# Will this change to a Trainium2 kernel pass its check?

The kernel runs 3 model parts in a row (bertl, olmo1, exaone) on the 8 cores of one Trainium2 chip. It is written with Tile and Bass and kept as a source tree under src/, which a build step joins into one file. The check builds it, runs it in the instruction-level simulator with the race detector on, and compares the outputs with a reference. The source before the change passes.

## The change

~~~diff
--- a/src/bertl/ffn.py
+++ b/src/bertl/ffn.py
@@ -3,7 +3,7 @@
 from src.common import norms
 from src.common.banks import emptied, hold, keep_warm, turn, work
 from src.common.exchange import PAIR, to_peer
-from src.common.kit import ACT, ALU
+from src.common.kit import ACT, ALU, copy
 from src.common.stream import fetched, rows_view, slot
 def up(k, who):
     x = k.t[("h1", "h1_peer")[who]]
@@ -58,8 +58,7 @@
         engine = (k.act, k.dve)[z]
         engine.wait_ge(k.ready[b], r + 1)
         dst, src = k.t["y_part"][:, 4 * z : 4 * z + 4, :], k.bank[b][:, : 4 * TOK].rearrange("p (m c) -> p m c", m=4)
-        copy = k.act.copy(dst, src) if z == 0 else k.dve.tensor_copy(dst, src)
-        copy.then_inc(k.free[b])
+        copy(k, engine, dst, src).then_inc(k.free[b])
         k.pool.wait_ge(k.free[b], r + 1)
     to_peer(k, k.t["y_peer"][:].rearrange("p m c -> p (m c)"), k.t["y_part"][:].rearrange("p m c -> p (m c)"), "r_b_y")
     k.dve.wait_ge(k.sem("b_x1n"), 8)
--- a/src/bertl/plan.py
+++ b/src/bertl/plan.py
@@ -10,8 +10,7 @@
 T_ATT = T_OWN + 1
 T_NEXT = T_ATT + 12
 T_DOWN = T_NEXT + 3
-T_KEYS = T_DOWN + 2
-T_ROWS = T_KEYS + 4
+T_ROWS = T_DOWN + 2
 T_END = T_ROWS + 1
 L_MIX = 0
 L_NORM_A = L_MIX + 2
--- a/src/common/kit.py
+++ b/src/common/kit.py
@@ -14,6 +14,8 @@
         if name not in self.named:
             self.named[name] = self.tc.alloc_semaphore(name, fresh=name.startswith("r_"))
         return self.named[name]
+def copy(k, engine, out, src):
+    return k.act.copy(out, src) if engine is k.act else k.dve.tensor_copy(out, src)
 def over_tiles(ap, n):
     p, f = ap.shape
     return ap.unsqueeze(1).to_broadcast([p, n, f])
--- a/src/exaone/final.py
+++ b/src/exaone/final.py
@@ -1,5 +1,5 @@
 from src.common.banks import emptied, half_words, turn
-from src.common.kit import ALU
+from src.common.kit import ALU, copy
 from src.exaone.config import GM
 from src.exaone.project_out import normed
 from src.order import base
@@ -19,8 +19,7 @@
         engine = (k.act, k.dve)[z]
         engine.wait_ge(k.ready[b], r + 1)
         out, src = k.t["y2_rows"][:, z * 1024 : z * 1024 + 1024], half_words(k, b)[:16, :]
-        copy = k.act.copy(out, src) if z == 0 else k.dve.tensor_copy(out, src)
-        copy.then_inc(k.free[b])
+        copy(k, engine, out, src).then_inc(k.free[b])
     for z in range(2):
         k.pool.wait_ge(*emptied(k, turn, base("fin_rows", ring=1) + z))
     k.pool.sem_inc(k.sem("y2_done"), 1)
--- a/src/exaone/keys.py
+++ b/src/exaone/keys.py
@@ -1,28 +1,19 @@
-from src.bertl import plan as first
 from src.common.banks import half_words, turn
+from src.common.kit import copy
 from src.common.stream import fetched, slot
 from src.olmo1 import plan as before
 from src.order import base
-def early(k, j):
-    transposes(k, j, first.T_KEYS + j - 4)
-    if j == 4:
-        k.act.wait_ge(k.sem("pair_sent"), 32)
-    copy(k, j, first.T_KEYS + j - 4, k.act)
 def run(k, j):
-    transposes(k, j, base("keys", j, ring=1))
-    copy(k, j, base("keys", j, ring=1), (k.act, k.dve)[j % 2])
-def transposes(k, j, u):
-    b, r = turn(u)
+    b, r = turn(base("keys", j, ring=1))
     s = slot(k, before.N_KEYS + j // 4).rearrange("p (b a d) -> p b a d", b=8, a=8)
     fetched(k, k.pe, before.N_KEYS + j // 4)
     k.pe.wait_ge(k.free[b], r)
-    for half in range(2):
-        for a in range(8):
-            last = k.pe.transpose(half_words(k, b)[half * 64 : half * 64 + 64, a * 128 : a * 128 + 128], s[:, j % 4 * 2 + half, a, :], k.tab["ident"])
+    for a in range(8):
+        for half in range(2):
+            out = half_words(k, b)[half * 64 : half * 64 + 64, a * 128 : a * 128 + 128]
+            last = k.pe.transpose(out, s[:, j % 4 * 2 + half, a, :], k.tab["ident"])
     last.then_inc(k.ready[b])
-def copy(k, j, u, engine):
-    b, r = turn(u)
+    engine = (k.act, k.dve)[j % 2]
     engine.wait_ge(k.ready[b], r + 1)
-    done = k.act.copy(k.t["kt"][:, j, :], half_words(k, b)) if engine is k.act else k.dve.tensor_copy(k.t["kt"][:, j, :], half_words(k, b))
-    done.then_inc(k.free[b])
+    copy(k, engine, k.t["kt"][:, j, :], half_words(k, b)).then_inc(k.free[b])
 
--- a/src/exaone/loads.py
+++ b/src/exaone/loads.py
@@ -1,4 +1,3 @@
-from src.bertl import plan as early
 from src.common.banks import filled, turn
 from src.common.constants import fetch_rows
 from src.common.stream import Load, block, slot
@@ -15,7 +14,7 @@
         out.append(Load([(v[:, :4], src[:, :4]), (v[:, 4:], src[:, 4:])], release[z]))
     return out
 def keys(k):
-    return cache(k, before.N_KEYS, tensors(k)["k_past"], [filled(k, turn, base("keys", 3, ring=1)), filled(k, turn, early.T_KEYS + 3)])
+    return cache(k, before.N_KEYS, tensors(k)["k_past"], [filled(k, turn, base("keys", j, ring=1)) for j in (3, 7)])
 def weight_loads(k):
     w = tensors(k)
     out = [block(k, plan.N_Q, w["w_q"], 16, 256, None)]
--- a/src/olmo1/attention.py
+++ b/src/olmo1/attention.py
@@ -1,5 +1,5 @@
 from src.common.banks import emptied, filled, half_words, hold, turn, work
-from src.common.kit import ACT, ALU, X
+from src.common.kit import ACT, ALU, X, copy
 from src.olmo1.qkv import AT
 from src.order import base
 FIRST = [0, 512, 896, 1152]
@@ -42,8 +42,8 @@
     for a in range(t + 1):
         at = FIRST[a] + (t - a) * 128
         dst, src = k.t["pt2"][:, j, at : at + 128], out[:, a * 128 : a * 128 + 128]
-        copy = k.act.copy(dst, src) if j == 0 else k.dve.tensor_copy(dst, src)
-    copy.then_inc(k.free[b])
+        done = copy(k, engine, dst, src)
+    done.then_inc(k.free[b])
 def mix(k, half, j):
     b, r = hold(base("mix", half, j, ring=2))
     for t in (2 * half, 2 * half + 1):
--- a/src/olmo1/down.py
+++ b/src/olmo1/down.py
@@ -1,4 +1,5 @@
 from src.common.banks import emptied, work
+from src.common.kit import copy
 from src.common.exchange import CREDIT, SENT, scatter
 from src.common.stream import fetched, rows_view, slot
 from src.olmo1 import plan
@@ -19,8 +20,7 @@
     if t >= 1 and n < 2:
         engine.wait_ge(k.sem(f"o_sent{t - 1}"), 16)
     dst = k.t["part"][:, n * 512 : n * 512 + 512]
-    copy = k.act.copy(dst, k.bank[b]) if n % 2 == 0 else k.dve.tensor_copy(dst, k.bank[b])
-    copy.then_inc(k.free[b])
+    copy(k, engine, dst, k.bank[b]).then_inc(k.free[b])
     if n == 3:
         send(k, t)
 def send(k, t):
--- a/src/olmo1/fold.py
+++ b/src/olmo1/fold.py
@@ -1,5 +1,5 @@
 from src.common.banks import emptied, turn, work
-from src.common.kit import ALU
+from src.common.kit import ALU, copy
 from src.common.stream import fetched, rows_view, slot
 from src.olmo1 import plan
 from src.olmo1.config import GA
@@ -24,8 +24,7 @@
             engine = (k.act, k.dve)[i % 2]
             engine.wait_ge(k.ready[b], r + 1)
             dst, src = w[:, 2 * i : 2 * i + 2, :], k.bank[b].rearrange("p (a n) -> p a n", a=2)
-            copy = k.act.copy(dst, src) if i % 2 == 0 else k.dve.tensor_copy(dst, src)
-            copy.then_inc(k.free[b])
+            copy(k, engine, dst, src).then_inc(k.free[b])
 def ready(k, engine, z):
     for i in range(4):
         engine.wait_ge(*emptied(k, work, plan.W_FOLD + 4 * z + i))
--- a/src/olmo1/oproj.py
+++ b/src/olmo1/oproj.py
@@ -1,6 +1,6 @@
 from src.common.banks import emptied, hold, work
 from src.common.exchange import ARRIVED, scatter
-from src.common.kit import ALU
+from src.common.kit import ALU, copy
 from src.common.stream import fetched, rows_view, slot
 from src.olmo1 import plan
 from src.order import base
@@ -15,13 +15,12 @@
     for j in range(2):
         mm = k.pe.matmul(k.bank[b], k.t["mix2"][:, j, t * 128 : t * 128 + 128], w[:, j, n * 512 : n * 512 + 512], start=j == 0, stop=j == 1)
     mm.then_inc(k.ready[b])
-    engine = (k.act, k.dve, k.act, k.act)[n]
+    engine = (k.act, k.dve)[n % 2]
     engine.wait_ge(k.ready[b], r + 1)
     if t >= 2 and n < 2:
         engine.wait_ge(k.sem(f"o_mid_sent{t - 2}"), 16)
     dst = k.t[f"part_o{t % 2}"][:, n * 512 : n * 512 + 512]
-    copy = k.act.copy(dst, k.bank[b]) if n != 1 else k.dve.tensor_copy(dst, k.bank[b])
-    copy.then_inc(k.free[b])
+    copy(k, engine, dst, k.bank[b]).then_inc(k.free[b])
     if n == 3:
         send(k, t)
 def send(k, t):
--- a/src/order.py
+++ b/src/order.py
@@ -10,8 +10,8 @@
     return out + [("mix", 1, 0), ("mix", 1, 1)]
 def ops(t):
     return [("op", t, n) for n in range(4)]
-MIDDLE = attention() + ops(2) + ops(3) + [("sum", 0), ("sum", 1), ("mean", 0), ("scale", 0)]
-MIDDLE += [("sum", 2), ("sum", 3), ("mean", 1), ("keys", 0), ("keys", 1), ("scale", 1), ("keys", 2), ("keys", 3)]
+MIDDLE = attention() + ops(2) + ops(3) + [("sum", 0), ("keys", 4), ("sum", 1), ("mean", 0), ("keys", 5), ("scale", 0), ("keys", 6), ("sum", 2), ("sum", 3), ("mean", 1)]
+MIDDLE += [("keys", 7), ("scale", 1)] + [("keys", j) for j in range(4)]
 G = [[(z, 1, i) for z in ("gate", "up")] for i in range(8)]
 D = [[("down", t, n) for n in range(4)] for t in range(4)]
 LAST = [(z, 0, i) for i in range(8) for z in ("gate", "up")] + D[0] + D[1] + [("red", 0), ("hand_over",), *G[0], ("rows", 0), *G[1], G[2][0]]
--- a/src/schedule.py
+++ b/src/schedule.py
@@ -104,8 +104,6 @@
         b_ffn.up(k, who)
     for who in (PEER, OWN):
         b_ffn.down(k, who)
-    for j in range(4, 8):
-        e_keys.early(k, j)
     b_norm_m.run(k)
 def olmo1(k):
     o_handoff.run(k)
~~~

## Review

The diff moves keys 4 to 7 from the early turns of src/bertl/plan.py into MIDDLE of src/order.py, so turn numbers, engine order and releases all shift. This look at src/order.py asks how base computes a turn from a name, and in which places MIDDLE is consumed.

~~~text
$ cat -n src/order.py | sed -n '1,70p'
1	from src.olmo1 import plan
2	def attention():
3	    ops = [("op", t, n) for t in range(2) for n in range(4)]
4	    out = []
5	    for i in range(13):
6	        out += [("scores", i)] * (i < 8) + [("weigh", i - 1)] * (1 <= i < 9) + [("turned", i - 3)] * (3 <= i < 11)
7	        if i == 8:
8	            out += [("mix", 0, 0), ("mix", 0, 1)]
9	        out += ops[2 * (i - 9) : 2 * (i - 8)] if i > 8 else []
10	    return out + [("mix", 1, 0), ("mix", 1, 1)]
11	def ops(t):
12	    return [("op", t, n) for n in range(4)]
13	MIDDLE = attention() + ops(2) + ops(3) + [("sum", 0), ("sum", 1), ("mean", 0), ("scale", 0)]
14	MIDDLE += [("sum", 2), ("sum", 3), ("mean", 1), ("keys", 0), ("keys", 1), ("scale", 1), ("keys", 2), ("keys", 3)]
15	G = [[(z, 1, i) for z in ("gate", "up")] for i in range(8)]
16	D = [[("down", t, n) for n in range(4)] for t in range(4)]
17	LAST = [(z, 0, i) for i in range(8) for z in ("gate", "up")] + D[0] + D[1] + [("red", 0), ("hand_over",), *G[0], ("rows", 0), *G[1], G[2][0]]
18	LAST += [("project",), G[2][1], ("head_norm",), G[3][0], ("rotate",), G[3][1], ("score",), G[4][0], ("red", 1), G[4][1], ("weights",), ("rows", 1), ("mix3",)]
19	LAST += [*G[5], ("mixed",), ("o3",), *G[6], *G[7], D[2][0], ("x31",), D[2][1], ("x31_norm",), *D[2][2:], ("gu3",), D[3][0], ("d3",), *D[3][1:]]
20	LAST += [("red", 2), ("rows", 2), ("fin",), ("fin_norm",), ("red", 3), ("rows", 3), ("fin_rows",)]
21	ORDER = MIDDLE + LAST
22	USES = {"scores": (1, 0, 0), "weigh": (0, 0, 0), "turned": (0, 1, 0), "mix": (0, 0, 1), "op": (1, 0, 0), "sum": (1, 0, 0), "mean": (0, 0, 1), "scale": (0, 0, 1)}
23	USES |= {"keys": (0, 1, 0), "gate": (1, 0, 0), "up": (0, 0, 0), "down": (1, 0, 0), "red": (1, 0, 0), "rows": (0, 1, 0), "hand_over": (0, 0, 0)}
24	USES |= {"project": (2, 0, 0), "head_norm": (1, 0, 0), "rotate": (1, 0, 0), "score": (1, 0, 2), "weights": (0, 1, 0), "mix3": (2, 0, 0), "mixed": (1, 0, 0)}
25	USES |= {"o3": (1, 0, 0), "x31": (1, 0, 0), "x31_norm": (1, 0, 0), "gu3": (1, 0, 0), "d3": (1, 0, 0), "fin": (1, 0, 0), "fin_norm": (1, 0, 0), "fin_rows": (0, 2, 0)}
26	BASE = {}
27	_at = (plan.W_END, plan.T_END, plan.L_END)
28	for _step in ORDER:
29	    BASE[_step] = _at
30	    _at = tuple(x + y for x, y in zip(_at, USES[_step[0]]))
31	def base(*step, ring=0):
32	    return BASE[step][ring]
~~~

Lines 23 and 27 to 32 of src/order.py show that each keys step takes one turn of the middle ring, counted from plan.T_END in list order; they do not show every consumer of MIDDLE. The keys hunk imports half_words and turn from src.common.banks. This look asks how that file maps turns to banks and counts, and who increments the free semaphores.

~~~text
$ cat -n src/common/banks.py | sed -n '1,60p'
1	from src.common.kit import BF, F32
2	WORK, TURN, HOLD = (0, 1, 2, 3), (4, 5), (6, 7)
3	def work(u):
4	    return WORK[u % 4], u // 4
5	def turn(u):
6	    return TURN[u % 2], u // 2
7	def hold(u):
8	    return HOLD[u % 2], u // 2
9	def place(k):
10	    k.psum = k.nc.alloc_psum_tensor("psum", [128, 4096], F32)
11	    k.bank = [k.psum[:, b * 512 : b * 512 + 512] for b in range(8)]
12	    k.ready = [k.sem(f"ready{b}") for b in range(8)]
13	    k.free = [k.sem(f"free{b}") for b in range(8)]
14	def half_words(k, b):
15	    return k.bank[b].bitcast(BF)
16	def keep_warm(k, b, n):
17	    for _ in range(n):
18	        k.pe.matmul(k.bank[b], k.tab["ident"], k.t["tab"][:, :512], start=True, stop=True)
19	def filled(k, ring, u):
20	    b, r = ring(u)
21	    return k.ready[b], r + 1
22	def emptied(k, ring, u):
23	    b, r = ring(u)
24	    return k.free[b], r + 1
~~~

Lines 5 to 6 and 19 to 24 of src/common/banks.py alternate turns over banks 4 and 5 with counts of u // 2. Hazards now open: a turn user left with old numbers, key loads released too late or too early, a late kt write, and fetch order. This look asks who uses these names across src/.

~~~text
$ grep -rnE 'turn\(|filled\(|T_[A-Z]+|N_KEYS|"kt"|pair_sent|MIDDLE|ORDER|e_keys' src
src/olmo1/trig.py:4:    b, r = turn(plan.T_TRIG)
src/olmo1/trig.py:13:    k.dve.wait_ge(*filled(k, turn, plan.T_TRIG))
src/olmo1/reduce.py:16:        k.pool.wait_ge(*filled(k, work, base("red", t)))
src/olmo1/reduce.py:22:    b, r = turn(for_this)
src/olmo1/reduce.py:30:    k.dve.wait_ge(*filled(k, turn, for_this))
src/olmo1/plan.py:4:QKV_ORDER = "q0 k0 rq0 q1 rk0 k1 rq1 v0 rk1 v1 v2 v3".split()
src/olmo1/plan.py:5:W_END = W_QKV + len(QKV_ORDER)
src/olmo1/plan.py:6:T_VEC = before.T_NEXT
src/olmo1/plan.py:7:T_TRIG = T_VEC + 1
src/olmo1/plan.py:8:T_END = before.T_END
src/olmo1/plan.py:12:N_KEYS = N_QKV + 3
src/olmo1/plan.py:13:N_O = N_KEYS + 2
src/olmo1/fold.py:7:    k.dve.wait_ge(*emptied(k, turn, plan.T_VEC))
src/olmo1/attention.py:21:        k.act.wait_ge(*filled(k, turn, base("turned", u - 4, ring=1)))
src/olmo1/attention.py:33:    b, r = turn(base("turned", u, ring=1))
src/olmo1/loads.py:8:    used = [filled(k, work, plan.W_QKV + plan.QKV_ORDER.index(n)) for n in ("q1", "k1", "v3")]
src/olmo1/loads.py:11:    out.append(block(k, plan.N_O, w["w_o"], 2, 2048, filled(k, work, base("op", 3, 3))))
src/olmo1/loads.py:14:            out.append(block(k, plan.N_GU + 2 * q + z, w[n][:, q * 256 : q * 256 + 256], 16, 256, filled(k, work, base("gate", 1, 2 * q + 1))))
src/olmo1/loads.py:16:        out.append(block(k, plan.N_DOWN + i, w["w_down"][i * 256 : i * 256 + 256, :], 2, 2048, filled(k, work, base("down", 3, 3))))
src/olmo1/qkv.py:8:AT = {n: plan.W_QKV + i for i, n in enumerate(plan.QKV_ORDER)}
src/olmo1/qkv.py:18:    k.dve.wait_ge(*emptied(k, turn, plan.T_TRIG))
src/olmo1/qkv.py:19:    for name in plan.QKV_ORDER:
src/olmo1/qkv.py:37:    k.dve.wait_ge(*filled(k, work, AT[name]))
src/olmo1/qkv.py:39:        k.dve.wait_ge(*filled(k, work, AT["r" + PAIRS[i - 2]]))
src/olmo1/qkv.py:48:    k.act.wait_ge(*filled(k, work, AT["r" + pair]))
src/olmo1/qkv.py:60:    k.act.wait_ge(*filled(k, work, AT[f"v{t}"]))
src/bertl/rows.py:5:    b, r = turn(plan.T_ROWS)
src/bertl/rows.py:15:    b, r = turn(plan.T_ROWS)
src/bertl/turn_x.py:6:        b, r = turn(plan.T_X + t)
src/bertl/turn_x.py:22:    b, r = turn(plan.T_OWN)
src/bertl/turn_x.py:29:    k.dve.wait_ge(*filled(k, turn, plan.T_OWN))
src/bertl/turn_x.py:33:        engine.wait_ge(*emptied(k, turn, plan.T_X + t))
src/bertl/plan.py:7:T_X = 0
src/bertl/plan.py:8:T_VEC = T_X + 3
src/bertl/plan.py:9:T_OWN = T_VEC + 1
src/bertl/plan.py:10:T_ATT = T_OWN + 1
src/bertl/plan.py:11:T_NEXT = T_ATT + 12
src/bertl/plan.py:12:T_DOWN = T_NEXT + 3
src/bertl/plan.py:13:T_KEYS = T_DOWN + 2
src/bertl/plan.py:14:T_ROWS = T_KEYS + 4
(102 lines in all)
~~~

That list was cut at 40 of 102 lines, so the users are not complete; it shows turn users in src/olmo1/attention.py, at lines 21 and 33. A diff hunk there replaces the j test with engine. This look asks which engine turned selects and waits on, and how the pt2 readers are ordered against both.

~~~text
$ cat -n src/olmo1/attention.py | sed -n '1,80p'
1	from src.common.banks import emptied, filled, half_words, hold, turn, work
2	from src.common.kit import ACT, ALU, X
3	from src.olmo1.qkv import AT
4	from src.order import base
5	FIRST = [0, 512, 896, 1152]
6	def scores(k, u):
7	    if u == 0:
8	        for n in ("rq0", "rk0", "rq1", "rk1", "v3"):
9	            k.pe.wait_ge(*emptied(k, work, AT[n]))
10	    t, j = u // 2, u % 2
11	    n = t * 128 + 128
12	    b, r = work(base("scores", u))
13	    ps = k.bank[b]
14	    k.pe.wait_ge(k.free[b], r)
15	    k.pe.matmul(ps[:, :n], k.t["q2"][:, j, t * 128 : n], k.t["k2"][:, j, :n], start=True, stop=False)
16	    k.pe.matmul(ps[:, n - 128 : n], k.tab["ident"], k.tab["causal"], start=False, stop=True).then_inc(k.ready[b])
17	    k.dve.wait_ge(k.ready[b], r + 1)
18	    k.dve.tensor_reduce(k.t["stat2"][:, 0, u : u + 1], ps[:, :n], X, ALU.max, negate=True).then_inc(k.sem("o_max"))
19	    k.act.wait_ge(k.sem("o_max"), u + 1)
20	    if u >= 4:
21	        k.act.wait_ge(*filled(k, turn, base("turned", u - 4, ring=1)))
22	    stat = k.t["stat2"]
23	    k.act.activation(k.t["p2"][:, u % 4, :n], ps[:, :n], ACT.Exp, bias=stat[:, 0, u : u + 1], accum_out=stat[:, 1, u : u + 1]).then_inc(k.free[b])
24	def weigh(k, u):
25	    n, stat = u // 2 * 128 + 128, k.t["stat2"]
26	    k.dve.wait_ge(*emptied(k, work, base("scores", u)))
27	    k.dve.reciprocal(stat[:, 2, u : u + 1], stat[:, 1, u : u + 1]).then_inc(k.sem("o_inv"))
28	    k.dve.wait_ge(k.sem("o_inv"), u + 1)
29	    p = k.t["p2"][:, u % 4, :n]
30	    k.dve.tensor_scalar(p, p, stat[:, 2, u : u + 1], None, ALU.mult).then_inc(k.sem("o_weighed"))
31	def turned(k, u):
32	    t, j = u // 2, u % 2
33	    b, r = turn(base("turned", u, ring=1))
34	    out = half_words(k, b)
35	    k.pe.wait_ge(k.sem("o_weighed"), u + 1)
36	    k.pe.wait_ge(k.free[b], r)
37	    for a in range(t + 1):
38	        last = k.pe.transpose(out[:, a * 128 : a * 128 + 128], k.t["p2"][:, u % 4, a * 128 : a * 128 + 128], k.tab["ident"])
39	    last.then_inc(k.ready[b])
40	    engine = (k.act, k.dve)[j]
41	    engine.wait_ge(k.ready[b], r + 1)
42	    for a in range(t + 1):
43	        at = FIRST[a] + (t - a) * 128
44	        dst, src = k.t["pt2"][:, j, at : at + 128], out[:, a * 128 : a * 128 + 128]
45	        copy = k.act.copy(dst, src) if j == 0 else k.dve.tensor_copy(dst, src)
46	    copy.then_inc(k.free[b])
47	def mix(k, half, j):
48	    b, r = hold(base("mix", half, j, ring=2))
49	    for t in (2 * half, 2 * half + 1):
50	        k.pe.wait_ge(*emptied(k, turn, base("turned", 2 * t + j, ring=1)))
51	    k.pe.wait_ge(k.free[b], r)
52	    last = 2 * half + 1
53	    for a in range(last + 1):
54	        skip = 128 if a == last else 0
55	        at = FIRST[a] + half * 256 - a * 128
56	        mm = k.pe.matmul(k.bank[b][:, skip:256], k.t["v2"][:, a, j * 128 : j * 128 + 128], k.t["pt2"][:, j, at + skip : at + 256], start=a == 0, stop=a == last)
57	    mm.then_inc(k.ready[b])
58	    k.act.wait_ge(k.ready[b], r + 1)
59	    k.act.copy(k.t["mix2"][:, j, half * 256 : half * 256 + 256], k.bank[b][:, :256]).then_inc(k.free[b])
~~~

The cut list printed no line of src/exaone/keys.py, which is known here only from the diff, while src/schedule.py holds the removed early loop. This look at src/schedule.py asks where MIDDLE steps are dispatched and on what position the engines meet key 4 to key 7 now.

~~~text
$ cat -n src/schedule.py | sed -n '60,139p'
60	    kin = {n: arena.kin(k, n) for n in ends}
61	    for name, tensor in k.t.items():
62	        end = ends.get(name) or next((ends[n] for n in kin if name in kin[n]), (k.sem("end"), 1))
63	        done.setdefault(end, []).append(tensor[:])
64	    return done
65	def body(k, pid):
66	    constants.fetch(k)
67	    constants.fetch_rows(k, k.act, k.t["b_raw"], [b_tensors(k)[n] for n in B_VECTORS], "b_vec_in")
68	    k.pool.wait_ge(k.sem("full1"), 32)
69	    constants.fetch_rows(k, k.pool, k.t["o_raw"], [o_tensors(k)[n] for n in ("g_a", "g_m")], "o_vec_in")
70	    o_loads.fetch_small(k)
71	    e_loads.fetch_small(k)
72	    loads = b_loads.weight_loads(k) + o_loads.weight_loads(k, e_loads.keys(k)) + e_loads.weight_loads(k)
73	    stream_loads(k, loads, pid)
74	    bertl(k)
75	    olmo1(k)
76	    for step in ORDER:
77	        STEPS[step[0]](k, *step[1:])
78	    end(k)
79	def stream_loads(k, loads, pid):
80	    b_loads.fetch_block_rows(k, pid)
81	    stream.issue(k, loads, 0, 2)
82	    b_loads.fetch_own_rows(k, pid)
83	    stream.issue(k, loads, 2, 8)
84	    for arrival, first, last in (("r_b_mix", 8, 21), ("r_o_n", 21, 26), ("r_o_h1", 26, len(loads))):
85	        k.sp.wait_ge(k.sem(arrival), ARRIVED)
86	        stream.issue(k, loads, first, last)
87	def bertl(k):
88	    constants.make(k)
89	    b_turn_x.block_positions(k)
90	    b_qkv.project_qk(k)
91	    constants.to_columns(k, k.t["b_raw"], k.t["b_vec"], VEC_ROWS, "b_vec_in", 160, b_plan.T_VEC)
92	    b_qkv.project_v(k)
93	    b_qkv.copy_out(k)
94	    b_turn_x.own_positions(k)
95	    b_attention.run(k)
96	    b_oproj.exchange(k)
97	    constants.to_columns(k, k.t["o_raw"], k.t["o_vec"], 32, "o_vec_in", 32, o_plan.T_VEC)
98	    o_trig.run(k)
99	    e_setup.run(k)
100	    b_oproj.run(k)
101	    b_norm_a.run(k)
102	    o_fold.diagonals(k)
103	    for who in (OWN, PEER):
104	        b_ffn.up(k, who)
105	    for who in (PEER, OWN):
106	        b_ffn.down(k, who)
107	    for j in range(4, 8):
108	        e_keys.early(k, j)
109	    b_norm_m.run(k)
110	def olmo1(k):
111	    o_handoff.run(k)
112	    b_rows.run(k)
113	    o_fold.run(k)
114	    o_qkv.run(k)
115	    b_rows.send(k)
116	STEPS = {"scores": o_attention.scores, "weigh": o_attention.weigh, "turned": o_attention.turned, "mix": o_attention.mix, "op": o_oproj.run}
117	STEPS |= {"sum": o_oproj.add_up, "mean": o_norm_m.mean, "scale": o_norm_m.scale, "keys": e_keys.run}
118	STEPS |= {"gate": o_gate_up.gate, "up": o_gate_up.up, "down": o_down.run, "red": o_reduce.run, "rows": o_reduce.rows}
119	STEPS |= {"hand_over": e_query.hand_over, "project": e_query.project, "head_norm": e_query.head_norm, "rotate": e_query.rotate}
120	STEPS |= {"score": e_softmax.score, "weights": e_softmax.weights, "mix3": e_values.mix, "mixed": e_values.mixed}
121	STEPS |= {"o3": e_out.attention_part, "x31": e_out.sum_attention, "x31_norm": e_out.after_attention, "gu3": e_ffn.run}
122	STEPS |= {"d3": e_out.ffn_part, "fin": e_out.sum_ffn, "fin_norm": e_final.run, "fin_rows": e_final.rows}
123	def end(k):
124	    k.pool.wait_ge(k.sem("sent"), SENT + 16 * 3)
125	    k.pool.wait_ge(k.sem("credits_out"), 32)
126	    for t in range(4):
127	        k.pool.wait_ge(k.sem(f"o_mid_sent{t}"), 16)
128	        k.pool.wait_ge(k.sem(f"o_sent{t}"), 16)
129	    k.pool.wait_ge(k.sem("pair_sent"), 32)
130	    rows_sent(k, 1 + 4 * 4)
131	    k.pool.sem_inc(k.sem("end"), 1)
~~~

Line 40 of src/olmo1/attention.py gives ACT for j 0 and DVE for j 1, the old choice, so that hazard closes; lines 76 and 77 of src/schedule.py dispatch ORDER after bertl and olmo1. The removed early copy made ACT wait for pair_sent. This look asks where kt, its neighbours and pair_sent are placed, incremented and awaited.

~~~text
$ grep -rnE '"kt"|\bkt\b|pair_sent|y_part|y_peer|h1_peer|part_o[0-3]?' src
src/olmo1/oproj.py:22:    dst = k.t[f"part_o{t % 2}"][:, n * 512 : n * 512 + 512]
src/olmo1/oproj.py:30:    scatter(k, k.t[f"recv_o{t}"][:], k.t[f"part_o{t % 2}"][:], f"r_o_mid{t}", "R (S c) f -> S (R c) f", sent=f"o_mid_sent{t}")
src/bertl/ffn.py:9:    x = k.t[("h1", "h1_peer")[who]]
src/bertl/ffn.py:35:    to_peer(k, k.t["h1_peer"][:].rearrange("p m c -> p (m c)"), k.t["h1"][:].rearrange("p m c -> p (m c)"), "r_b_h1")
src/bertl/ffn.py:60:        dst, src = k.t["y_part"][:, 4 * z : 4 * z + 4, :], k.bank[b][:, : 4 * TOK].rearrange("p (m c) -> p m c", m=4)
src/bertl/ffn.py:64:    to_peer(k, k.t["y_peer"][:].rearrange("p m c -> p (m c)"), k.t["y_part"][:].rearrange("p m c -> p (m c)"), "r_b_y")
src/bertl/ffn.py:67:    k.dve.tensor_tensor(k.t["x1n"][:], k.t["x1n"][:], k.t["y_peer"][:], ALU.add).then_inc(k.sem("b_x1n"))
src/schedule.py:129:    k.pool.wait_ge(k.sem("pair_sent"), 32)
src/common/arena.py:49:    "h1_peer": (10752, [128, 8, 96], BF),
src/common/arena.py:50:    "y_peer": (12288, [128, 8, 96], BF),
src/common/arena.py:51:    "y_part": (68608, [128, 8, 96], BF),
src/common/arena.py:72:    "part_o0": (16384, [128, 2048], BF),
src/common/arena.py:73:    "part_o1": (8192, [128, 2048], BF),
src/common/arena.py:95:    "kt": (61440, [128, 8, 1024], BF),
src/common/exchange.py:22:        k.pool.remote_dma(out, src, remote_sem=k.sem(arrival), local_sem=k.sem("pair_sent"), pid=peer.peer_pid, routing_id=peer.peer_routing_id,
src/exaone/softmax.py:20:                mm = k.pe.matmul(k.bank[b][32 * g : 32 * g + 32, :], q, k.t["kt"][:, 2 * g + jj, z * 512 : z * 512 + 512], start=jj == 0, stop=jj == 1)
src/exaone/keys.py:9:        k.act.wait_ge(k.sem("pair_sent"), 32)
src/exaone/keys.py:26:    done = k.act.copy(k.t["kt"][:, j, :], half_words(k, b)) if engine is k.act else k.dve.tensor_copy(k.t["kt"][:, j, :], half_words(k, b))
~~~

The grep gives the complete pair_sent waits: src/schedule.py:129 and removed src/exaone/keys.py:9. src/common/arena.py puts kt at 61440, 2048 bytes per j, so slot 3 starts at 67584, slot 4 at 69632; y_part starts at 68608, 1536 bytes long, overlapping both. Which other tiles lie in 61440 to 77824, and how are overlaps ordered?

~~~text
$ cat -n src/common/arena.py | sed -n '1,80p'
1	from src.common.kit import BF, F32
2	SLOTS, SLOT = 15, 8192
3	CONST, RING = 0, 11264
4	WORK = RING + SLOTS * SLOT
5	END = WORK + 78592
6	SIZE = {BF: 2, F32: 4}
7	CONSTANTS = {
8	    "tab": (0, [128, 560], BF),
9	    "ones_f": (1248, [128, 128], F32),
10	    "ones_h": (1760, [128, 2, 128], BF),
11	    "eps": (2272, [128, 2], F32),
12	    "b_vec": (2304, [128, 70], F32),
13	    "b_raw": (2656, [70, 128], BF),
14	    "scaled_bq": (2912, [128, 2], F32),
15	    "y0": (3072, [128, 8, 96], BF),
16	    "rows_mine0": (6656, [128, 2, 512], BF),
17	    "prod": (3072, [64, 4, 8, 4], F32),
18	    "y0_rows": (4608, [96, 1024], BF),
19	    "trig": (6656, [128, 2, 512], BF),
20	    "o_vec": (8704, [128, 32], F32),
21	    "e_vec": (8832, [128, 32], F32),
22	    "e_gain": (8960, [128, 2], F32),
23	    "turn": (8992, [128, 3, 128], F32),
24	    "mean64": (10528, [128, 128], F32),
25	    "hid3": (11040, [128, 4, 16], BF),
26	    "one_col": (11168, [128, 1], F32),
27	}
28	BERTL = {
29	    "tab_f": (53248, [128, 560], F32),
30	    "xb": (0, [128, 3, 1024], BF),
31	    "xo": (8704, [96, 1024], BF),
32	    "xt": (10752, [128, 8, 384], BF),
33	    "xot": (16896, [128, 8, 96], BF),
34	    "q": (18432, [128, 2, 384], BF),
35	    "k": (19968, [128, 2, 384], BF),
36	    "v": (21504, [128, 3, 256], BF),
37	    "p": (23040, [128, 4, 384], BF),
38	    "pt0": (26112, [128, 2, 3, 384], BF),
39	    "pt1": (53248, [128, 2, 3, 384], BF),
40	    "stat": (30720, [128, 3, 12], F32),
41	    "mix": (30880, [128, 8, 2, 3, 16], BF),
42	    "mixr": (32416, [128, 8, 96], BF),
43	    "x1": (33952, [128, 8, 96], F32),
44	    "sq": (37024, [128, 8, 96], BF),
45	    "rstd": (38560, [128, 2, 96], F32),
46	    "h1": (39328, [128, 8, 96], BF),
47	    "x1n": (40864, [128, 8, 96], F32),
48	    "hid": (43936, [128, 2, 16, 96], BF),
49	    "h1_peer": (10752, [128, 8, 96], BF),
50	    "y_peer": (12288, [128, 8, 96], BF),
51	    "y_part": (68608, [128, 8, 96], BF),
52	    "y": (50080, [128, 8, 96], F32),
53	}
54	OLMO1 = {
55	    "nt": (0, [128, 8, 8, 64], BF),
56	    "nord": (8192, [128, 8, 512], BF),
57	    "ab": (16384, [128, 2, 2, 512], BF),
58	    "diag_g": (18432, [128, 16, 128], BF),
59	    "q2": (20480, [128, 2, 512], BF),
60	    "k2": (22528, [128, 2, 512], BF),
61	    "v2": (24576, [128, 4, 256], BF),
62	    "p2": (26624, [128, 4, 512], BF),
63	    "pt2": (30720, [128, 2, 1280], BF),
64	    "n0": (53248, [128, 8, 64], F32),
65	    "n0_sq": (55296, [128, 8, 64], BF),
66	    "nb": (56320, [128, 8, 64], BF),
67	    "root2": (50176, [128, 2, 64], F32),
68	    "o_raw": (57856, [32, 128], BF),
69	    "trig_raw": (58112, [128, 2, 4, 2, 64], BF),
70	    "fsum": (60416, [128, 2, 96], F32),
71	    "stat2": (50688, [128, 3, 8], F32),
72	    "part_o0": (16384, [128, 2048], BF),
73	    "part_o1": (8192, [128, 2048], BF),
74	    "recv_o0": (39936, [128, 2048], BF),
75	    "recv_o1": (44032, [128, 2048], BF),
76	    "recv_o2": (61440, [128, 2048], BF),
77	    "recv_o3": (65536, [128, 2048], BF),
78	    "ht0": (0, [128, 8, 16, 32], BF),
79	    "ht1": (8192, [128, 8, 16, 32], BF),
80	    "hid2": (16384, [128, 8, 256], BF),
~~~

Lines 76 and 77 of src/common/arena.py show recv_o2 and recv_o3 ending at 69632, below kt slot 4; slot 4 meets the last 512 bytes of y_part. The printed half leaves the other tiles and the ordering unknown. This look reads the rest: who else lies from 69632 up, and does arena order overlapping tiles by itself?

~~~text
$ cat -n src/common/arena.py | sed -n '80,159p'
80	    "hid2": (16384, [128, 8, 256], BF),
81	    "gate": (20480, [128, 2, 256], F32),
82	    "recv": (22528, [128, 2, 2048], BF),
83	    "part": (30720, [128, 2048], BF),
84	    "x2": (35840, [128, 16, 64], F32),
85	    "c2": (53248, [128, 2, 16, 32], F32),
86	    "sq2": (57344, [128, 2, 16, 32], BF),
87	    "hb": (59392, [128, 2, 16, 32], BF),
88	    "mix2": (48128, [128, 2, 512], BF),
89	    "rows_mine1": (8192, [128, 2, 512], BF),
90	    "y1t": (51200, [128, 4, 16, 16], BF),
91	    "rows0": (53248, [128, 2048], BF),
92	    "rows1": (57344, [128, 2048], BF),
93	    "rows2": (0, [128, 2048], BF),
94	    "rows3": (4096, [128, 2048], BF),
95	    "kt": (61440, [128, 8, 1024], BF),
96	    "ones_g": (77824, [128, 128], F32),
97	}
98	EXAONE = {
99	    "dup": (61440, [128, 2, 3, 128], F32),
100	    "cs_raw": (64512, [1, 2, 32], BF),
101	    "cs": (64640, [1, 2, 128], F32),
102	    "e_raw": (65664, [32, 128], BF),
103	    "gain_raw": (65920, [2, 2, 64], BF),
104	    "turn_sin": (66176, [128, 3, 128], F32),
105	    "x3e": (39936, [128, 8, 256], BF),
106	    "o3e": (44032, [128, 8, 256], BF),
107	    "qf": (48128, [128, 3, 16], F32),
108	    "qf_sq": (48320, [128, 48], F32),
109	    "root3": (48512, [128, 2, 48], F32),
110	    "qr": (48896, [128, 5, 16], BF),
111	    "qp": (49056, [128, 4, 2, 8, 4], BF),
112	    "stat3": (50688, [128, 8], F32),
113	    "vn": (51072, [16, 64], BF),
114	    "d3e": (61440, [128, 8, 256], BF),
115	    "p3": (65536, [128, 1024], BF),
116	    "pt3": (67584, [128, 8, 128], BF),
117	    "diag": (69632, [128, 4, 64], F32),
118	    "mix3": (72704, [128, 64], F32),
119	    "mix3e": (72960, [128, 4, 64], BF),
120	    "mt3": (73472, [128, 2, 16], BF),
121	    "sq3": (73536, [128, 16, 16], F32),
122	    "part3": (74560, [128, 16], F32),
123	    "t3": (74624, [128, 16, 16], F32),
124	    "x31": (75648, [128, 16, 16], F32),
125	    "x31b": (76672, [128, 16, 16], BF),
126	    "o3m": (77184, [128, 256], BF),
127	    "d3m": (65536, [128, 256], BF),
128	    "y2": (66048, [128, 16, 16], BF),
129	    "y2_rows": (68608, [16, 2048], BF),
130	    "gate3": (78336, [128, 4, 16], F32),
131	    "one_row": (67712, [1, 128], F32),
132	}
133	def kin(k, name):
134	    found, todo = {name}, [name]
135	    while todo:
136	        lo, hi = k.span[todo.pop()]
137	        todo += (new := {n for n, (a, b) in k.span.items() if a < hi and lo < b} - found)
138	        found |= new
139	    return found
140	def place(k):
141	    nc = k.nc
142	    base = (nc.sbuf_base + 31) // 32 * 32
143	    slab = nc.alloc_sbuf_tensor("slab", [128, END // 4], F32)
144	    areas = [(CONST, RING, CONSTANTS), (WORK, END, BERTL), (WORK, END, OLMO1), (WORK, END, EXAONE)]
145	    areas.append((RING, WORK, {f"slot{i}": (i * SLOT, [128, SLOT // 2], BF) for i in range(SLOTS)}))
146	    for start, end, plan in areas:
147	        for name, (at, shape, dtype) in plan.items():
148	            size = SIZE[dtype]
149	            for n in shape[1:]:
150	                size *= n
151	            assert start + at + size <= end, name
152	            k.span[name] = (start + at, start + at + size)
153	            k.t[name] = nc.alloc_sbuf_tensor_at(name, shape, dtype, offset=base + start + at)
~~~

Lines 117 to 132 of src/common/arena.py and 133 to 153 show placement at fixed offsets without any wait of its own, so ordering of kt slot 4 against y_part must come from engines. The diff also moves op n=3 from ACT to DVE. This look at src/olmo1/oproj.py asks which n the send awaits and where recv_o2, recv_o3 are read.

~~~text
$ cat -n src/olmo1/oproj.py | sed -n '1,60p'
1	from src.common.banks import emptied, hold, work
2	from src.common.exchange import ARRIVED, scatter
3	from src.common.kit import ALU
4	from src.common.stream import fetched, rows_view, slot
5	from src.olmo1 import plan
6	from src.order import base
7	def run(k, t, n):
8	    b, r = work(base("op", t, n))
9	    if n == 0:
10	        fetched(k, k.pe, plan.N_O)
11	        for j in range(2):
12	            k.pe.wait_ge(*emptied(k, hold, base("mix", t // 2, j, ring=2)))
13	    k.pe.wait_ge(k.free[b], r)
14	    w = rows_view(slot(k, plan.N_O), 2, 2048)
15	    for j in range(2):
16	        mm = k.pe.matmul(k.bank[b], k.t["mix2"][:, j, t * 128 : t * 128 + 128], w[:, j, n * 512 : n * 512 + 512], start=j == 0, stop=j == 1)
17	    mm.then_inc(k.ready[b])
18	    engine = (k.act, k.dve, k.act, k.act)[n]
19	    engine.wait_ge(k.ready[b], r + 1)
20	    if t >= 2 and n < 2:
21	        engine.wait_ge(k.sem(f"o_mid_sent{t - 2}"), 16)
22	    dst = k.t[f"part_o{t % 2}"][:, n * 512 : n * 512 + 512]
23	    copy = k.act.copy(dst, k.bank[b]) if n != 1 else k.dve.tensor_copy(dst, k.bank[b])
24	    copy.then_inc(k.free[b])
25	    if n == 3:
26	        send(k, t)
27	def send(k, t):
28	    for n in range(4):
29	        k.pool.wait_ge(*emptied(k, work, base("op", t, n)))
30	    scatter(k, k.t[f"recv_o{t}"][:], k.t[f"part_o{t % 2}"][:], f"r_o_mid{t}", "R (S c) f -> S (R c) f", sent=f"o_mid_sent{t}")
31	def add_up(k, t):
32	    b, r = work(base("sum", t))
33	    k.pe.wait_ge(k.sem(f"r_o_mid{t}"), ARRIVED)
34	    k.pe.wait_ge(k.free[b], r)
35	    for m in range(16):
36	        mm = k.pe.matmul(k.bank[b][:, m * 16 : m * 16 + 16], k.t[f"recv_o{t}"][:, m * 128 : m * 128 + 128], k.tab["sum16"], start=True, stop=True)
37	    mm.then_inc(k.ready[b])
38	    k.dve.wait_ge(k.ready[b], r + 1)
39	    ps = k.bank[b][:, :256].rearrange("p (z m c) -> p z m c", z=2, m=8)
40	    res = k.t["y0"][:, :, 32 + t * 16 : 48 + t * 16].unsqueeze(1).to_broadcast([128, 2, 8, 16])
41	    k.dve.tensor_tensor(k.t["x2"][:, :, t * 16 : t * 16 + 16].rearrange("p (z m) c -> p z m c", z=2), ps, res, ALU.add).then_inc(k.free[b])
~~~

Lines 28 and 29 of src/olmo1/oproj.py await every n, closing the n=3 engine move for the send; line 33 makes PE await r_o_mid0 before key 4, leaving the pair send as the open read. Which steps lead from r_b_y to o_mid, and does keep_warm or another T_ROWS or T_DOWN user write turn banks 4 or 5 there?

~~~text
$ grep -rnE 'keep_warm\(|T_ROWS|T_DOWN|"r_b_y"|"r_b_h1"|"r_o_n"|"r_o_h1"|ARRIVED|local_sem|b_x1n' src
src/olmo1/norm_m.py:3:from src.common.exchange import ARRIVED, gather
src/olmo1/norm_m.py:25:    k.pool.wait_ge(*((k.sem("o_mid_sent3"), 16) if half == 0 else (k.sem("r_o_h0"), ARRIVED)))
src/olmo1/reduce.py:2:from src.common.exchange import ARRIVED, give_credit, to_rank0
src/olmo1/reduce.py:7:    k.pe.wait_ge(k.sem(f"r_o_part{t}"), ARRIVED)
src/olmo1/handoff.py:21:    gather(k, k.t["nt"][:].rearrange("p s m c -> p s (m c)"), k.t["nb"][:].rearrange("p m c -> p (m c)"), "r_o_n", "R p f -> S p R f")
src/olmo1/qkv.py:2:from src.common.exchange import ARRIVED
src/olmo1/qkv.py:14:    k.pe.wait_ge(k.sem("r_o_n"), ARRIVED)
src/olmo1/qkv.py:17:    k.dve.wait_ge(k.sem("r_o_n"), ARRIVED)
src/olmo1/gate_up.py:2:from src.common.exchange import ARRIVED
src/olmo1/gate_up.py:11:        k.pe.wait_ge(k.sem(f"r_o_h{half}"), ARRIVED)
src/olmo1/oproj.py:2:from src.common.exchange import ARRIVED, scatter
src/olmo1/oproj.py:33:    k.pe.wait_ge(k.sem(f"r_o_mid{t}"), ARRIVED)
src/bertl/norm_a.py:22:        k.pool.tensor_scalar(k.t["x1n"][:, m, :], x1[:, m, :], g, b, ALU.mult, ALU.add).then_inc(k.sem("b_x1n"))
src/bertl/rows.py:3:from src.common.exchange import ARRIVED, to_rank0
src/bertl/rows.py:5:    b, r = turn(plan.T_ROWS)
src/bertl/rows.py:15:    b, r = turn(plan.T_ROWS)
src/bertl/rows.py:17:    k.pool.wait_ge(k.sem("r_o_n"), ARRIVED)
src/bertl/turn_x.py:8:        keep_warm(k, b, (6, 2, 2)[t])
src/bertl/plan.py:12:T_DOWN = T_NEXT + 3
src/bertl/plan.py:13:T_KEYS = T_DOWN + 2
src/bertl/plan.py:14:T_ROWS = T_KEYS + 4
src/bertl/plan.py:15:T_END = T_ROWS + 1
src/bertl/ffn.py:30:        k.pe.wait_ge(k.sem("r_b_h1"), PAIR)
src/bertl/ffn.py:32:    keep_warm(k, b, 6)
src/bertl/ffn.py:35:    to_peer(k, k.t["h1_peer"][:].rearrange("p m c -> p (m c)"), k.t["h1"][:].rearrange("p m c -> p (m c)"), "r_b_h1")
src/bertl/ffn.py:37:    ring, u = ((hold, plan.L_DOWN), (turn, plan.T_DOWN))[who]
src/bertl/ffn.py:57:        b, r = turn(plan.T_DOWN + z)
src/bertl/ffn.py:64:    to_peer(k, k.t["y_peer"][:].rearrange("p m c -> p (m c)"), k.t["y_part"][:].rearrange("p m c -> p (m c)"), "r_b_y")
src/bertl/ffn.py:65:    k.dve.wait_ge(k.sem("b_x1n"), 8)
src/bertl/ffn.py:66:    k.dve.wait_ge(k.sem("r_b_y"), PAIR)
src/bertl/ffn.py:67:    k.dve.tensor_tensor(k.t["x1n"][:], k.t["x1n"][:], k.t["y_peer"][:], ALU.add).then_inc(k.sem("b_x1n"))
src/bertl/ffn.py:69:    k.dve.wait_ge(k.sem("b_x1n"), 9)
src/bertl/qkv.py:14:    keep_warm(k, b, 4)
src/bertl/oproj.py:5:from src.common.exchange import ARRIVED, scatter
src/bertl/oproj.py:21:            keep_warm(k, b, 2)
src/bertl/oproj.py:22:            k.pe.wait_ge(k.sem("r_b_mix"), ARRIVED)
src/schedule.py:16:from src.common.exchange import ARRIVED, AT_RANK0, SENT, rows_sent
src/schedule.py:84:    for arrival, first, last in (("r_b_mix", 8, 21), ("r_o_n", 21, 26), ("r_o_h1", 26, len(loads))):
src/schedule.py:85:        k.sp.wait_ge(k.sem(arrival), ARRIVED)
src/common/banks.py:16:def keep_warm(k, b, n):
(50 lines in all)
~~~

The src grep before this one named line 22 of src/common/exchange.py, a remote_dma with a remote and a local semaphore. Key 4 now has no pair_sent wait. This look asks where lib defines how remote_sem and local_sem order the source read for the race detector.

~~~text
$ grep -rnE 'remote_sem|local_sem|race_detect|RaceDetector|happens.before|vector.clock' lib/concourse
(library or docs, not printed)
~~~

The rule for arrivals was not shown. T_DOWN and T_ROWS users show no stale number. This look asks in docs what orders a sender's overwrite after a send.

~~~text
$ grep -rnE 'local_sem|remote_sem.*(order|read|source)|arriv.*(source|overwrit|sender)|source.*(still|reread|overwrit)' docs
(library or docs, not printed)
~~~

The docs lines did not show whether an arrival orders the sender's source read; that point stays open. Bank numbering, the engine choice of turned and the op send are closed by printed lines. One remaining doubt is y_part against kt slot 4. The question is whether the check accepts the order through the peer's arrival.

## Verdict

1. Keys 4 to 7 leave bertl for MIDDLE, and ACT loses its wait for pair_sent; op n=3 and the copies of keys 5 and 7 move from ACT to DVE; the copy helper is otherwise a rewrite.
2. Banks: T_ROWS falls by 4, an even number. src/order.py:27-30 and src/common/banks.py:5-6 renumber the turns from T_END. Key 4 follows turned 7, waits for free at r, and each turn still gives one ready and one free. No mismatch appears.
3. turned: engine is ACT for j 0 and DVE for j 1 (src/olmo1/attention.py:40), as before.
4. Op: src/olmo1/oproj.py:28-29 waits for all four n. DVE at n=1 takes the o_mid_sent wait before n=3.
5. kt slots 4 to 7 start at 69632, where recv_o3 ends (src/common/arena.py:77, 95). Slots 0 to 3 follow sums 2 and 3 on PE, the readers of recv_o2 and recv_o3.
6. Loads: the first keys release is key 3, issued after key 7, so the later key 7 likely delays nothing; the issue code was not read.
7. Main risk: y_part (68608 to 70144) is read by the pair send and overlaps slot 4. Now PE waits for r_o_mid0 (oproj.py:33) before key 4; the peer waits for r_b_y (src/bertl/ffn.py:66) before its later sends, so the source has likely been read. The detector's rule for arrivals was not read; this is open, but likely holds.
8. The swapped transpose loops write the same disjoint regions. The kernel likely passes.

Forecast: passes.

## The check

~~~text
tile_stack_bertl_olmo1_exaone.py: 47 modules, 1792 lines
Relative error of output 0 in the simulator: 3.034e-03
Relative error of output 1 in the simulator: 5.762e-03
Relative error of output 2 in the simulator: 8.779e-03
1 passed
~~~

## What the pass rests on

The check passed, so nothing contradicts the order read in src/order.py, though it shows no reason. kt slots 0 to 3 share bytes with recv_o2 and recv_o3, and src/olmo1/oproj.py:30 fills those by scatter. This look at src/common/exchange.py asks how scatter writes the receive tile and what orders it locally.

~~~text
$ cat -n src/common/exchange.py | sed -n '1,70p'
1	from concourse.replica_groups import get_cc_xor_peer_info
2	from src.common.kit import CORES, GROUPS
3	ARRIVED = 16
4	CREDIT = 16
5	SENT = 16 * 4
6	def route(logical):
7	    return get_cc_xor_peer_info(logical, logical % CORES)
8	AT_RANK0 = sum(route(r).peer_dma_mask.bit_count() for r in range(CORES))
9	def to_rank0(k, parts, arrival, sent):
10	    for arm in k.pool.switch_core_id(n=128):
11	        rank, peer = arm.logical % CORES, route(arm.logical)
12	        for out, src in parts(rank):
13	            k.pool.remote_dma(out, src, remote_sem=k.sem(arrival), local_sem=k.sem(sent), pid=peer.peer_pid, routing_id=peer.peer_routing_id,
14	                              dma_engine_mask=peer.peer_dma_mask)
15	        if rank:
16	            k.pool.sem_inc(k.sem(arrival), AT_RANK0 * len(parts(rank)))
17	PAIR = 16
18	def to_peer(k, out, src, arrival):
19	    for arm in k.pool.switch_core_id(n=128):
20	        peer = get_cc_xor_peer_info(arm.logical, 1)
21	        assert peer.peer_dma_mask.bit_count() == PAIR
22	        k.pool.remote_dma(out, src, remote_sem=k.sem(arrival), local_sem=k.sem("pair_sent"), pid=peer.peer_pid, routing_id=peer.peer_routing_id,
23	                          dma_engine_mask=peer.peer_dma_mask)
24	def rows_sent(k, sends):
25	    for arm in k.pool.switch_core_id(n=128):
26	        k.pool.wait_ge(k.sem("rows_sent"), sends * route(arm.logical).peer_dma_mask.bit_count())
27	def scatter(k, out, src, arrival, pattern, first=False, sent="sent"):
28	    return k.pool.remote_dma_broadcast_einops(out, src, remote_sem=k.sem(arrival), local_sem=k.sem(sent), rearrange=pattern,
29	                                              bir_kernel_barrier=GROUPS if first else None)
30	def gather(k, out, src, arrival, pattern, sent="sent"):
31	    return k.pool.remote_dma_broadcast_einops(out, src, remote_sem=k.sem(arrival), local_sem=k.sem(sent), repeat=pattern)
32	def give_credit(k, credit):
33	    return k.pool.remote_sem_update_broadcast(k.sem(credit), k.sem("credits_out"), replica_group_size=8)
~~~

Lines 27 to 29 of src/common/exchange.py show scatter writing the receive tile by a remote broadcast whose arrival semaphore is given; nothing there waits locally. PE waits for r_o_mid2 in sum 2. The question is whether placing key 0 where the change puts key 4, with all turns and waits otherwise kept, makes the check object.

Against recv_o2 and recv_o3 the change looks safe: the keys placed before sum 2 and sum 3 are 4 to 6, whose kt slots begin at 69632, where recv_o3 ends. Key 0 writes 61440 to 63488, inside recv_o2. If key 0 takes the place of key 4 after sum 0, ACT copies into those bytes after PE has waited for r_o_mid0 but before its wait for r_o_mid2 in sum 2. Nothing read orders that copy with the remote writes of recv_o2, so the kernel should fail with a data race.

~~~diff
--- a/src/order.py
+++ b/src/order.py
@@ -10,8 +10,8 @@
     return out + [("mix", 1, 0), ("mix", 1, 1)]
 def ops(t):
     return [("op", t, n) for n in range(4)]
-MIDDLE = attention() + ops(2) + ops(3) + [("sum", 0), ("keys", 4), ("sum", 1), ("mean", 0), ("keys", 5), ("scale", 0), ("keys", 6), ("sum", 2), ("sum", 3), ("mean", 1)]
-MIDDLE += [("keys", 7), ("scale", 1)] + [("keys", j) for j in range(4)]
+MIDDLE = attention() + ops(2) + ops(3) + [("sum", 0), ("keys", 0), ("sum", 1), ("mean", 0), ("keys", 5), ("scale", 0), ("keys", 6), ("sum", 2), ("sum", 3), ("mean", 1)]
+MIDDLE += [("keys", 7), ("scale", 1)] + [("keys", j) for j in (4, 1, 2, 3)]
 G = [[(z, 1, i) for z in ("gate", "up")] for i in range(8)]
 D = [[("down", t, n) for n in range(4)] for t in range(4)]
 LAST = [(z, 0, i) for i in range(8) for z in ("gate", "up")] + D[0] + D[1] + [("red", 0), ("hand_over",), *G[0], ("rows", 0), *G[1], G[2][0]]
~~~

The simulator stops with a data race from the race detector between the ACT copy into kt slot 0 and the remote write of recv_o2, or the PE read of recv_o2 in sum 2.

~~~text
tile_stack_bertl_olmo1_exaone.py: 47 modules, 1792 lines
E   concourse.bass_interp.WorkerRaceCondition: Worker process crashed during simulation: 3 (exit code 1), 4 (exit code 1), 5 (exit code 1), 6 (exit code 1), 7 (exit code 1)
E   Worker 3 raised bass_rust.RaceCondition: Multi-core race on timed_kernel/kt_177: prior op issued by core 2, current op issued by core 2 (detected on core 2)
E   WRITE(timed_kernel/kt_177) without proper synchronization with prior op WRITE(timed_kernel/recv_o2_158) that updates r_o_mid2 to 2, but this WRITE only waited on r_o_mid2 >= 0.
E   Prior Instruction I-3139 :  PL RemoteDMABroadcastHostgenTriggerAnt wait:S[free3]>=22 out=[dt.bfloat16@timed_kernel/recv_o2_158_set:[[2048, 128], [1, 2048]]] in=[dt.bfloat16@timed_kernel/part_o0_154_set:[[2048, 128], [1, 2048]]] contiguous_bytes=4096 remote_sem=180 remote_sem_name=r_o_mid2 local_sem_update=SyncUpdate(sync_type='semaphore', id=181, ant_name='o_mid_sent2', update_mode='sem-add-imm', update_value=16, update_reg=None) src_stride_d=4194304 src_stride_i=262144 src_stride_j=0 dst_stride_s=4194304 dst_stride_i=262144 dst_stride_j=0 dim_i=16 dim_j=1 dst_shared=False cce=0 cce_dtype=0 replica_group_size=8 port_peer_only=False  layer=timed_kernel
E   Current Instruction I-3209 : ACT TensorCopy wait:S[ready5]>=16 out=[dt.bfloat16@timed_kernel/kt_177_set:[[8192, 128], [1, 1024]]] in=[dt.bfloat16@psum_set+5120:[[8192, 128], [1, 1024]]]  update:S[free5]++1 layer=timed_kernel
E   Prior WRITE AP: PhysicalAccessPattern(ap=[[2048, 16], [1, 2048]], offset=65536, dtype=dt.bfloat16, dynamic_ap_info=None, memref='timed_kernel/recv_o2_158', memsetref='timed_kernel/recv_o2_158_set', shape_register=None, bass_ap=None)
E   Current WRITE AP: PhysicalAccessPattern(ap=[[8192, 128], [1, 1024]], offset=0, dtype=dt.bfloat16, dynamic_ap_info=None, memref='timed_kernel/kt_177', memsetref='timed_kernel/kt_177_set', shape_register=None, bass_ap=None)
E   Shadow view of prior WRITE:1319
E   Shadow view of current WRITE:1411
E   Prior Instruction Traceback:
E     File "test_sim_stack_bertl_olmo1_exaone.py", line 1161, in test_tile_stack_bertl_olmo1_exaone
E       _rtest()
E     File "test_sim_stack_bertl_olmo1_exaone.py", line 867, in test_tile_stack_bertl_olmo1_exaone
E       _ret = tile_stack_bertl_olmo1_exaone_kernel(tc, ins, outs)
E     File "src/main.py:6, in tile_stack_bertl_olmo1_exaone_kernel
E       schedule__run(tc, ins, outs)
E     File "src/schedule.py:49, in schedule__run
E       schedule__body(k, pid)
E     File "src/schedule.py:77, in schedule__body
E       schedule__STEPS[step[0]](k, *step[1:])
E     File "src/olmo1/oproj.py:25, in olmo1_oproj__run
E       olmo1_oproj__send(k, t)
E     File "src/olmo1/oproj.py:29, in olmo1_oproj__send
E       common_exchange__scatter(k, k.t[f"recv_o{t}"][:], k.t[f"part_o{t % 2}"][:], f"r_o_mid{t}", "R (S c) f -> S (R c) f", sent=f"o_mid_sent{t}")
E     File "src/common/exchange.py:28, in common_exchange__scatter
E       return k.pool.remote_dma_broadcast_einops(out, src, remote_sem=k.sem(arrival), local_sem=k.sem(sent), rearrange=pattern,
E     File "concourse/bass.py", line 830, in remote_dma_broadcast_einops
E   Current Instruction Traceback:
E     File "test_sim_stack_bertl_olmo1_exaone.py", line 1161, in test_tile_stack_bertl_olmo1_exaone
E       _rtest()
E     File "test_sim_stack_bertl_olmo1_exaone.py", line 867, in test_tile_stack_bertl_olmo1_exaone
E       _ret = tile_stack_bertl_olmo1_exaone_kernel(tc, ins, outs)
E     File "src/main.py:6, in tile_stack_bertl_olmo1_exaone_kernel
E       schedule__run(tc, ins, outs)
E     File "src/schedule.py:49, in schedule__run
E       schedule__body(k, pid)
E     File "src/schedule.py:77, in schedule__body
E       schedule__STEPS[step[0]](k, *step[1:])
E     File "src/exaone/keys.py:18, in exaone_keys__run
...
E     File "src/common/kit.py:18, in common_kit__copy
E       return k.act.copy(out, src) if engine is k.act else k.dve.tensor_copy(out, src)
E   caused by RuntimeError: in instruction I-3209: OpDebugInfo(OpDebugInfoData { op_name: None, tensorizer_id: None, filename: Some("tile_stack_bertl_olmo1_exaone.py"), lineno: Some(45), bass_funcname: Some("common_kit__copy"), kernel_name: Some("test_tile_stack_bertl_olmo1_exaone:timed_kernel"), 
E   (The other workers' errors are in this exception's `raised`, and on stderr.)
1 failed
~~~

## Why

In src/order.py the changed MIDDLE puts keys 4 to 6 between sums 0 and 2, and key 7 and keys 0 to 3 after sum 3; with that order the check passed. In src/common/arena.py, kt slots 4 to 7 start at 69632, where recv_o3 ends; slots 0 to 3 share bytes with recv_o2 and recv_o3. With keys 0 and 4 exchanged, the run stopped with a RaceCondition: the ACT copy into kt had waited on r_o_mid2 only for 0, against the remote write of recv_o2. The runs do not isolate what orders the pair send's read of y_part against kt slot 4 without the pair_sent wait on ACT. In the earlier source and the version that passed, keys 0 to 3 stood after sums 2 and 3; with key 0 before sum 2 the run failed.

Read before the verdict: src/order.py:1-70, src/common/banks.py:1-60, src/olmo1/attention.py:1-80, src/schedule.py:60-139, src/common/arena.py:1-80, src/common/arena.py:80-159, src/olmo1/oproj.py:1-60.
